# Will this change to a Trainium2 kernel pass its check?

The kernel runs 4 model parts in a row (eva02, gmlpl, whispd, pythia410) on the 8 cores of one Trainium2 chip. It is written with Tile and Bass and kept as a source tree under src/, which a build step joins into one file. The check builds it, runs it in the instruction-level simulator with the race detector on, and compares the outputs with a reference. The source before the change passes.

## The change

~~~diff
--- a/src/eva02/attention.py
+++ b/src/eva02/attention.py
@@ -139,6 +139,5 @@
         self.last = True
         self.urge_rows()
         self.run(self.n + 1 - self.round)
-        warm(self.env, self.s, self.k, 1)
         self.env.fill.put(self.s, len(self.env.fill.first), (7, 6, 1, 0))
 
--- a/src/eva02/ffn.py
+++ b/src/eva02/ffn.py
@@ -81,7 +81,6 @@
             wait(nc.vector, t)
             ready.append(s.dve(nc.vector.tensor_scalar(out=w.hidt[:, j, :], in0=ps, scalar1=p.cols2("g_hid", j), scalar2=p.cols2("b_hid", j), op0=Alu.mult, op1=Alu.add)))
     s.keep(t, w.hid)
-    warm(env, s, k, 2)
     s.keep(ready, w.hidt, *a.homes(banks))
     return ready
 def down_slot(env, s, p, w, i, pair, ready, free=None):
--- a/src/eva02/own.py
+++ b/src/eva02/own.py
@@ -1,15 +1,17 @@
 from concourse.mybir import AluOpType as Alu
 from src.common.arena import BF16
 from src.common.norm import row_apply, row_stats
-from src.common.own import add_rows, seed_rows, sum_rows
+from src.common.own import add_rows, seed_rows
 from src.common.section import wait
 from src.eva02 import config as c
 def high(x):
     return x[:].bitcast(BF16)[:, 1::2]
-def sum_attention(env, s, p, k, w, pair):
-    ps = env.arena.pair(pair, 512, w.own)
-    ticks = sum_rows(env, s, k, ps, w.land, w.n, 16, [(k.ones[:, :w.own], p.brow[0]), (k.ident[:w.own, :w.own], w.xo)])
-    s.keep(ticks[-1], w.land, w.xo, p.brow[0], k.picks[16][0], k.ident, k.ones)
+def seed_attention(env, s, p, k, w, pair):
+    t = seed_rows(env, s, env.arena.pair(pair, 512, w.own), [(k.ones[:, :w.own], p.brow[0]), (k.ident[:w.own, :w.own], w.xo)])
+    s.keep(t, w.xo, p.brow[0], k.ident, k.ones)
+def sum_attention(env, s, k, w, pair):
+    ticks = add_rows(env, s, k, env.arena.pair(pair, 512, w.own), w.land, w.n, 16)
+    s.keep(ticks[-1], w.land, k.picks[16][0])
     return ticks
 def norm_attention(env, s, k, w, pair, ticks, pipe=None):
     nc = env.nc
--- a/src/eva02/steps.py
+++ b/src/eva02/steps.py
@@ -63,7 +63,8 @@
 def own_rows(env, k, p, pipe):
     pair = pipe.take()[0]
     with Section(env, "eva_own_a") as s:
-        ticks = own.sum_attention(env, s, p, k, p.w["a"], pair)
+        own.seed_attention(env, s, p, k, p.w["a"], pair)
+        ticks = own.sum_attention(env, s, k, p.w["a"], pair)
         own.norm_attention(env, s, k, p.w["a"], pair, ticks, pipe.use(s))
 def own_norm(env, k, p, wave, pair):
     with Section(env, f"eva_own_{wave}") as s:
@@ -108,11 +109,8 @@
 def gate_and_sums(env, k, p, pair):
     w = p.w["b"]
     with Section(env, "eva_gate_a") as s:
-        ticks = []
-        def sums():
-            ticks.extend(own.sum_attention(env, s, p, k, w, pair))
-            s.keep(ticks, env.arena.pairs[pair])
-        gate_slots(env, s, k, p, p.w["a"], range(2), beside=sums)
+        gate_slots(env, s, k, p, p.w["a"], range(2), beside=lambda: own.seed_attention(env, s, p, k, w, pair))
+        s.keep(own.sum_attention(env, s, k, w, pair), env.arena.pairs[pair])
 def down(env, k, p, wave, slots=None, idle=0):
     w, pairs = p.w[wave], env.arena.pairs
     slots = range(w.n) if slots is None else slots
@@ -123,7 +121,6 @@
             ps_done, mv = shared_stats.collect(env, s, k, w.st_all, w.mv, w.n, 6, c.EPS)
             s.keep(ps_done, pairs[3])
             env.fill.put(s, 2)
-            warm(env, s, k, 2)
             ready = ffn.norm_hidden(env, s, p, k, w, mv, (4, 5, 6), ps_done)
             s.keep(s.now("act"), p.cols2.cols)
         used = {}
--- a/src/gmlpl/steps.py
+++ b/src/gmlpl/steps.py
@@ -43,8 +43,7 @@
         done = between(s)
         warm(env, s, k, 3)
         wait(env.nc.tensor, done)
-        env.fill.put(s, 3, (7, 3, 2))
-        warm(env, s, k, 1)
+        env.fill.put(s, 4, (7, 3, 2))
         normed = spatial.norm_gate(env, s, p, w, mv)
         mixed = spatial.mix(env, s, p, k, w, (4, 5, 6), normed, ps_done)
         s.keep(mixed, pairs[2], pairs[3], w.u)
--- a/src/schedule.py
+++ b/src/schedule.py
@@ -57,13 +57,13 @@
         m.gather(ea.xn[:], SPREAD, a=16)
     gload.rows(env, g, stream, after=ea.rows)
     with meet(env, "b", eb.land[:]) as m:
-        eva.low(env, e, "a")
         eva.attend(env, pipe)
         m.scatter(eb.part[:], a=16)
     wload.attention_weights(env, w, stream, after=eb.land)
     with meet(env, "a", ea.st_all[:]) as m:
         eva.gate_and_sums(env, k, e, 2)
         m.gather(ea.st_rows[:], STATS)
+    eva.low(env, e, "a")
     with meet(env, "b", eb.rows[:]) as m:
         eva.own_norm(env, k, e, "b", 2)
         m.gather(eb.xn[:], SPREAD, a=16)
@@ -101,7 +101,7 @@
         m.scatter(ga.part[:], a=16)
         whisp.enter_rows(env, k, w, g.bout, 1)
         m.gather(w.y1[:], whisp.TO_ALL)
-        eva.pieces(env, 3, (7, 5))
+        eva.pieces(env, 2, (7, 5))
         gmlp.finish(env, k, g, "a", ea.out, 1)
         m.gather(ga.out[:], TO_DRAM, a=16)
         pload.keys(env, q, stream, pcache.CHUNKS[:3], after=w.xb)
--- a/src/whispd/enter.py
+++ b/src/whispd/enter.py
@@ -1,4 +1,4 @@
-from src.common.own import sum_rows
+from src.common.own import add_rows, seed_rows
 from src.common.section import wait
 from concourse import bass
 from src.whispd import config as c
@@ -9,12 +9,13 @@
 def own_rows(env, s, p, k, bias, pair):
     nc = env.nc
     ps = env.arena.pair(pair, 384, c.OWN)
-    ticks = sum_rows(env, s, k, ps, p.land, 1, c.OWN, [(k.ones[:, :c.OWN], bias), (k.ident[:c.OWN, :c.OWN], p.x0)])
+    seed_rows(env, s, ps, [(k.ones[:, :c.OWN], bias), (k.ident[:c.OWN, :c.OWN], p.x0)])
+    env.fill.put(s, 1)
+    ticks = add_rows(env, s, k, ps, p.land, 1, c.OWN)
     s.keep(ticks[-1], p.land, p.x0, bias, k.picks[c.OWN][0], k.ident, k.ones)
     wait(nc.vector, ticks[0])
     a = s.dve(nc.vector.tensor_copy(p.y1[:, 0:384], ps[:, 0, :]))
     wait(nc.scalar, ticks[1])
     b = s.act(nc.scalar.copy(p.y1[:, 384:768], ps[:, 1, :]))
     s.keep([a, b], p.y1, env.arena.pairs[pair])
-    return [a, b]
 
--- a/src/whispd/steps.py
+++ b/src/whispd/steps.py
@@ -17,7 +17,6 @@
         t = row_norm(env, s, [p.ln[0]], [(p.xb[:], p.xn[:], None)], c.EPS)
         s.keep(t, p.xb, p.xn)
         env.fill.put(s, len(env.fill.left), (7, 5))
-        warm(env, s, k, 2)
 def self_attend(env, k, p):
     with Section(env, "whisp_self") as s:
         ready = turn(env, s, p, k, p.xn, p.ht, (4, 6), "g_a", "b_a", None)
~~~

## Review

The change moves eva.low behind gate_and_sums, splits sum_attention into a seed and an add part, and alters fill counts. This first look asks in what order src/schedule.py runs the phases around the moved call.

~~~text
$ cat -n src/schedule.py | sed -n '1,80p'
1	from concourse import mybir
2	from concourse.mybir import dt
3	from src.common.constants import Constants
4	from src.common.env import Env
5	from src.common.exchange import SPREAD, STATS, meet
6	from src.common.stream import Stream
7	from src.common.warm import Fill
8	from src.eva02 import config as ec
9	from src.eva02 import load as eload
10	from src.eva02 import steps as eva
11	from src.eva02.attention import Pipeline
12	from src.eva02.ffn import LastSlot, normalize
13	from src.eva02.pieces import Pieces as EvaPieces
14	from src.eva02.plan import Plan as EvaPlan
15	from src.gmlpl import config as gc
16	from src.gmlpl import load as gload
17	from src.gmlpl import steps as gmlp
18	from src.gmlpl.enter import OwnNorm
19	from src.gmlpl.pieces import Enter, Pieces as GmlpPieces
20	from src.gmlpl.plan import Plan as GmlpPlan
21	from src.pythia410 import cache as pcache
22	from src.pythia410 import config as pc
23	from src.pythia410 import load as pload
24	from src.pythia410 import steps as pythia
25	from src.pythia410.plan import Plan as PythiaPlan
26	from src.whispd import config as wc
27	from src.whispd import enter as wenter
28	from src.whispd import load as wload
29	from src.whispd import steps as whisp
30	from src.whispd.plan import Plan as WhispPlan
31	from src.whispd.source import Source
32	ZONES = (("const", 1792), ("front", 43520), ("main", 22528), ("wave_a", 33920), ("wave_b", 44288), ("side", 58496), ("link", 8192))
33	ORDERED = {mybir.EngineType.PE, mybir.EngineType.Activation, mybir.EngineType.DVE, mybir.EngineType.Pool}
34	TO_DRAM = "R (b a) d -> S b (R a) d"
35	def program(env, k, stream, e, g, w, q):
36	    ea, eb, ga, gb = e.w["a"], e.w["b"], g.w["a"], g.w["b"]
37	    pipe = Pipeline(env, e, k, 2)
38	    e.cols2.clear(env)
39	    w.cols.clear(env)
40	    eload.first(env, e, stream)
41	    wload.mask(env, w)
42	    eload.second(env, e, stream)
43	    wload.source(env, w, stream)
44	    eva.project(env, k, e)
45	    Source(env, w, k, env.fill)
46	    eload.third(env, e, stream)
47	    wload.ffn_weights(env, w, stream)
48	    with meet(env, "a", ea.land[:]) as m:
49	        eva.attend(env, pipe, 4, turn_over=True)
50	        m.scatter(ea.part[:], a=16)
51	    gload.win(env, g, stream, after=ea.land)
52	    eva.columns(env, k, e.cols2, w.cols, warmers=5)
53	    k.select(env)
54	    with meet(env, "a", ea.rows[:]) as m:
55	        eva.attend(env, pipe, 3)
56	        eva.own_rows(env, k, e, pipe)
57	        m.gather(ea.xn[:], SPREAD, a=16)
58	    gload.rows(env, g, stream, after=ea.rows)
59	    with meet(env, "b", eb.land[:]) as m:
60	        eva.low(env, e, "a")
61	        eva.attend(env, pipe)
62	        m.scatter(eb.part[:], a=16)
63	    wload.attention_weights(env, w, stream, after=eb.land)
64	    with meet(env, "a", ea.st_all[:]) as m:
65	        eva.gate_and_sums(env, k, e, 2)
66	        m.gather(ea.st_rows[:], STATS)
67	    with meet(env, "b", eb.rows[:]) as m:
68	        eva.own_norm(env, k, e, "b", 2)
69	        m.gather(eb.xn[:], SPREAD, a=16)
70	    eva.pieces(env, 3, (7, 6, 0))
71	    with meet(env, "a", ea.land[:]) as m:
72	        eva.down(env, k, e, "a")
73	        m.scatter(ea.part[:], a=16)
74	    eva.gate_and_seeds(env, k, e, 1)
75	    gload.wout(env, g, stream, after=eb.ht)
76	    with meet(env, "a", ga.rows[:], env.y0[0:2]) as m:
77	        eva.finish(env, k, e, "a", 1, OwnNorm(env, ga))
78	        m.gather(ga.xn[:], SPREAD, a=16)
79	        m.gather(ea.out[:], TO_DRAM, a=16)
80	    last = LastSlot(env, e, k, eb, 0)
~~~

The phases are printed: eva.low at line 60 of src/schedule.py runs before the eva.attend of line 61, and the change puts it after line 66. This look asks what src/eva02/steps.py does in gate_and_sums, down and finish after line 80.

~~~text
$ cat -n src/eva02/steps.py | sed -n '81,160p'
81	        s.keep(ready, p.cols2.cols)
82	    else:
83	        for kt in range(c.KT):
84	            g.block(kt)
85	    prime(env, s, k, Act.Silu)
86	    for i in slots:
87	        st = g.activate(i)
88	    if beside:
89	        beside()
90	    if w.n - 1 in slots:
91	        t = shared_stats.turn_out(env, s, k, w.hst, w.st_rows, 6, st, ready)
92	        s.keep(t, pairs[3])
93	def gate(env, k, p, wave, slots, pair_of):
94	    with Section(env, f"eva_gate_{wave}") as s:
95	        gate_slots(env, s, k, p, p.w[wave], slots, pair_of)
96	def gate_and_seeds(env, k, p, pair):
97	    with Section(env, "eva_gate_b") as s:
98	        env.fill.put(s, 1)
99	        gate_slots(env, s, k, p, p.w["b"], [0], extra=lambda: own.seed_ffn(env, s, p, k, p.w["a"], pair, True))
100	def gate_last(env, last):
101	    with Section(env, "eva_gate_last") as s:
102	        last.start(s)
103	        env.rank_on(env.nc.vector)
104	        env.fill.put(s, len(env.fill.left))
105	def finish_last(env, last):
106	    with Section(env, "eva_gate_out") as s:
107	        last.finish(s)
108	def gate_and_sums(env, k, p, pair):
109	    w = p.w["b"]
110	    with Section(env, "eva_gate_a") as s:
111	        ticks = []
112	        def sums():
113	            ticks.extend(own.sum_attention(env, s, p, k, w, pair))
114	            s.keep(ticks, env.arena.pairs[pair])
115	        gate_slots(env, s, k, p, p.w["a"], range(2), beside=sums)
116	def down(env, k, p, wave, slots=None, idle=0):
117	    w, pairs = p.w[wave], env.arena.pairs
118	    slots = range(w.n) if slots is None else slots
119	    with Section(env, f"eva_down_{wave}") as s:
120	        warm(env, s, k, idle)
121	        ready = None
122	        if 0 in slots:
123	            ps_done, mv = shared_stats.collect(env, s, k, w.st_all, w.mv, w.n, 6, c.EPS)
124	            s.keep(ps_done, pairs[3])
125	            env.fill.put(s, 2)
126	            warm(env, s, k, 2)
127	            ready = ffn.norm_hidden(env, s, p, k, w, mv, (4, 5, 6), ps_done)
128	            s.keep(s.now("act"), p.cols2.cols)
129	        used = {}
130	        for i in slots:
131	            used[i] = ffn.down_slot(env, s, p, w, i, i % 2, ready, used.get(i - 2))
132	def collect_hidden(env, k, p, wave):
133	    w = p.w[wave]
134	    with Section(env, f"eva_norm_{wave}") as s:
135	        done, mv = shared_stats.collect(env, s, k, w.st_all, w.mv, w.n, 6, c.EPS)
136	        s.keep(done, env.arena.pairs[3])
137	        s.keep(mv, w.mv)
138	        warm(env, s, k, 4)
139	def finish(env, k, p, wave, pair, norm, idle=0):
140	    w = p.w[wave]
141	    with Section(env, f"eva_out_{wave}") as s:
142	        warm(env, s, k, idle)
143	        if wave == "a":
144	            env.fill.put(s, 1)
145	            ps, ticks = own.sum_ffn(env, s, k, w, pair)
146	            done = own.copy_out(env, s, w, ps, norm.stats(s, ps, ticks, env.arena.pairs[pair]), pair)
147	            norm.apply(s, w.out, done)
148	        else:
149	            own.seed_ffn(env, s, p, k, w, pair, False)
150	            ps, ticks = own.sum_ffn(env, s, k, w, pair)
151	            done = own.add_residual(env, s, w, ps, ticks, pair)
152	            norm.stats(s, w.out[:].rearrange("p (h n) -> p h n", h=2), [done, None], w.out)
153	def store(env, w):
154	    for i in w.slots:
155	        t = c.ORDER[i]
156	        env.nc.sync.dma_start(out=env.outs[0][t * 128:(t + 1) * 128, :], in_=env.y0[i])
~~~

Line 89 of src/eva02/steps.py calls beside before turn_out at line 91, so the seeds stay before turn_out while the additions follow it. This look asks how src/common/own.py builds seed_rows, add_rows and sum_rows, and which waits each one makes.

~~~text
$ cat -n src/common/own.py | sed -n '1,60p'
1	from src.common.section import wait
2	def pick(k, n, b, a=16):
3	    wide, at = k.picks[a]
4	    return wide[:, at - a * b:at - a * b + a * n]
5	def seed_rows(env, s, ps, seeds, free=None):
6	    wait(env.nc.tensor, free)
7	    for h in range(ps.shape[1]):
8	        for i, (lhs, rhs) in enumerate(seeds):
9	            mm = env.nc.tensor.matmul(ps[:, h, :], lhsT=lhs, rhs=rhs[:, h * ps.shape[2]:(h + 1) * ps.shape[2]], start=i == 0, stop=False)
10	    return s.pe(mm)
11	def add_rows(env, s, k, ps, land, n, a, fresh=False):
12	    ticks = []
13	    for h in range(ps.shape[1]):
14	        for b in range(n):
15	            mm = env.nc.tensor.matmul(ps[:, h, :], lhsT=pick(k, n, b, a), rhs=land[:, b, h * ps.shape[2]:(h + 1) * ps.shape[2]], start=fresh and b == 0, stop=b == n - 1)
16	        ticks.append(s.pe(mm))
17	    return ticks
18	def sum_rows(env, s, k, ps, land, n, a, seeds):
19	    seed_rows(env, s, ps, seeds)
20	    return add_rows(env, s, k, ps, land, n, a)
~~~

The keep calls of the sections were seen but not their meaning. This look asks what Section in src/common/section.py records on keep and which waits follow from it.

~~~text
$ cat -n src/common/section.py | sed -n '1,80p'
1	from collections import namedtuple
2	Tick = namedtuple("Tick", "line n")
3	class Line:
4	    def __init__(self, tc, name, step=1):
5	        self.sem, self.step, self.n = tc.alloc_semaphore(name), step, 0
6	    def mark(self, inst):
7	        inst.then_inc(self.sem, self.step)
8	        self.n += self.step
9	        return Tick(self, self.n)
10	    @property
11	    def now(self):
12	        return Tick(self, self.n)
13	def flat(ticks):
14	    for t in ticks:
15	        if isinstance(t, (list, tuple)) and not isinstance(t, Tick):
16	            yield from flat(t)
17	        elif t is not None:
18	            yield t
19	def wait(engine, *ticks):
20	    top = {}
21	    for t in flat(ticks):
22	        if t.n > top.get(t.line, 0):
23	            top[t.line] = t.n
24	    for line, n in top.items():
25	        engine.wait_ge(line.sem, n)
26	class Section:
27	    def __init__(self, env, name):
28	        self.env, self.name, self.done = env, name, {}
29	        self.lines, self.kept, self.used, self.primed = env.lines, {}, {}, None
30	    def __enter__(self):
31	        for line in self.lines.values():
32	            line.n = 0
33	        self.guard = self.env.tc.tile_critical(name=self.name, done=self.done)
34	        self.guard.__enter__()
35	        return self
36	    def __exit__(self, *error):
37	        if error[0] is None:
38	            self.env.fill.settle(self)
39	            for (_, line), (tensor, n) in self.kept.items():
40	                self.done.setdefault((line.sem, n), []).append(tensor[:])
41	            for line in self.lines.values():
42	                if line.n:
43	                    self.done.setdefault((line.sem, line.n), [])
44	        return self.guard.__exit__(*error)
45	    def pe(self, inst):
46	        return self.lines["pe"].mark(inst)
47	    def act(self, inst):
48	        return self.lines["act"].mark(inst)
49	    def dve(self, inst):
50	        return self.lines["dve"].mark(inst)
51	    def pool(self, inst):
52	        return self.lines["pool"].mark(inst)
53	    def now(self, name):
54	        return self.lines[name].now
55	    def keep(self, ticks, *tensors):
56	        for tick in flat([ticks]):
57	            for tensor in tensors:
58	                key = tensor.name, tick.line
59	                if tick.n > self.kept.get(key, (None, 0))[1]:
60	                    self.kept[key] = tensor, tick.n
~~~

The norm_attention function of src/eva02/own.py was only partly shown by the diff. This look asks which tiles low reads and writes and what norm_attention leaves for it.

~~~text
$ cat -n src/eva02/own.py | sed -n '1,70p'
1	from concourse.mybir import AluOpType as Alu
2	from src.common.arena import BF16
3	from src.common.norm import row_apply, row_stats
4	from src.common.own import add_rows, seed_rows, sum_rows
5	from src.common.section import wait
6	from src.eva02 import config as c
7	def high(x):
8	    return x[:].bitcast(BF16)[:, 1::2]
9	def sum_attention(env, s, p, k, w, pair):
10	    ps = env.arena.pair(pair, 512, w.own)
11	    ticks = sum_rows(env, s, k, ps, w.land, w.n, 16, [(k.ones[:, :w.own], p.brow[0]), (k.ident[:w.own, :w.own], w.xo)])
12	    s.keep(ticks[-1], w.land, w.xo, p.brow[0], k.picks[16][0], k.ident, k.ones)
13	    return ticks
14	def norm_attention(env, s, k, w, pair, ticks, pipe=None):
15	    nc = env.nc
16	    ps = env.arena.pair(pair, 512, w.own)
17	    t = row_stats(env, s, w.ln, [(ps[:, h, :], ticks[h]) for h in range(2)], c.EPS)
18	    if pipe:
19	        pipe.maximum(pipe.round + 1)
20	    for h in range(2):
21	        wait(nc.scalar, w.ln.read[h])
22	        copied = s.act(nc.scalar.copy(w.x1[:, h * 512:(h + 1) * 512], ps[:, h, :]))
23	    if pipe:
24	        env.fill.put(s, 2, (7, 4))
25	        pipe.exponential(pipe.round + 1)
26	        pipe.ahead = True
27	    done = row_apply(env, s, w.ln, w.xn[:], w.x1[:], [t, copied])
28	    s.keep(copied, env.arena.pairs[pair])
29	    s.keep(done, w.xn, w.x1)
30	def low(env, s, w):
31	    t = s.pool(env.nc.gpsimd.tensor_tensor(out=w.xo[:], in0=w.x1[:], in1=high(w.x1), op=Alu.subtract))
32	    s.keep(t, w.x1, w.xo)
33	def seed_ffn(env, s, p, k, w, pair, whole):
34	    eye = k.ident[:w.own, :w.own]
35	    seeds = [(k.ones[:, :w.own], p.brow[1])] + [(eye, high(w.x1)), (eye, w.xo)] * whole
36	    t = seed_rows(env, s, env.arena.pair(pair, 512, w.own), seeds)
37	    s.keep(t, p.brow[1], k.ones, env.arena.pairs[pair])
38	    if whole:
39	        s.keep(t, w.x1, w.xo, k.ident)
40	def sum_ffn(env, s, k, w, pair):
41	    ps = env.arena.pair(pair, 512, w.own)
42	    ticks = add_rows(env, s, k, ps, w.land, w.n, 16)
43	    s.keep(ticks[-1], w.land, k.picks[16][0])
44	    return ps, ticks
45	def add_residual(env, s, w, ps, ticks, pair):
46	    for h in range(2):
47	        cols = slice(h * 512, (h + 1) * 512)
48	        wait(env.nc.vector, ticks[h])
49	        t = s.dve(env.nc.vector.tensor_tensor(out=w.out[:, cols], in0=ps[:, h, :], in1=w.x1[:, cols], op=Alu.add))
50	    s.keep(t, w.out, w.x1, env.arena.pairs[pair])
51	    return t
52	def copy_out(env, s, w, ps, ready, pair):
53	    for h in range(2):
54	        wait(env.nc.scalar, ready[h])
55	        copied = s.act(env.nc.scalar.copy(w.out[:, h * 512:(h + 1) * 512], ps[:, h, :]))
56	    s.keep(copied, w.out, env.arena.pairs[pair])
57	    return copied
~~~

The fill queue gets different counts and warm calls are removed. This look asks how Fill, warm and prime in src/common/warm.py work and which banks and waits they use.

~~~text
$ cat -n src/common/warm.py | sed -n '1,80p'
1	from src.common.section import wait
2	BANK = 7
3	def warm(env, s, k, n):
4	    if not n:
5	        return None
6	    from_ident = k.ident[:].unsqueeze(1).to_broadcast([128, 4, 128])
7	    wait(env.nc.tensor, s.used.get(BANK))
8	    for _ in range(n):
9	        mm = env.nc.tensor.matmul(env.arena.bank(BANK), lhsT=k.ident[:], rhs=from_ident, start=True, stop=True)
10	    t = s.pe(mm)
11	    s.keep(t, k.ident, *env.arena.homes([BANK]))
12	    return t
13	def prime(env, s, k, func):
14	    wait(env.nc.scalar, s.primed)
15	    s.primed = s.act(env.nc.scalar.activation(out=k.prime[:], in_=k.ones[:, :1], func=func))
16	    s.keep(s.primed, k.prime, k.ones)
17	class Fill:
18	    def __init__(self, env):
19	        self.env, self.first, self.left, self.held = env, [], [], []
20	    def add(self, work, needs=False):
21	        self.left.append((work, needs))
22	    def urge(self, work):
23	        self.first.append((work, False))
24	    def put(self, s, n=1, banks=(BANK,), hold=False):
25	        found = bool(self.first or self.left)
26	        for i in range(min(n, len(self.first) + len(self.left))):
27	            bank = banks[i % len(banks)]
28	            work, needs = (self.first or self.left).pop(0)
29	            self.settle(s, None if needs else bank)
30	            wait(self.env.nc.tensor, *(s.used.values() if needs else [s.used.get(bank)]))
31	            body = work(s, bank)
32	            next(body)
33	            self.held.append((bank, body))
34	            if not hold:
35	                self.settle(s, bank)
36	        return found
37	    def settle(self, s, bank=None):
38	        for held in [h for h in self.held if bank in (None, h[0])]:
39	            self.held.remove(held)
40	            try:
41	                next(held[1])
42	            except StopIteration as stop:
43	                s.used[held[0]] = stop.value
44	                s.keep(stop.value, *self.env.arena.homes([held[0]]))
~~~

Fill in src/common/warm.py pops urged works first and the others in the order added, so the changed counts shift which piece runs in which section; warm only writes bank 7. Pair and bank numbers such as pair 2 and bank 7 were printed without their mapping. This look asks how src/common/arena.py maps pairs and homes onto banks and tiles.

~~~text
$ cat -n src/common/arena.py | sed -n '1,60p'
1	from concourse import mybir
2	BF16, F32, U8 = mybir.dt.bfloat16, mybir.dt.float32, mybir.dt.uint8
3	WIDTH = {BF16: 2, F32: 4, U8: 1}
4	BASE = 16512
5	TOP = 229312
6	HOME = (0, 0, 1, 1, 2, 2, 3, 4)
7	class Zone:
8	    def __init__(self, nc, name, start, end):
9	        self.nc, self.name, self.start, self.end, self.at, self.high = nc, name, start, end, start, start
10	    def take(self, name, shape, dtype=BF16):
11	        size = WIDTH[dtype]
12	        for n in shape[1:]:
13	            size *= n
14	        size = (size + 31) // 32 * 32
15	        assert self.at + size <= self.end, f"zone {self.name}: {name} needs {size} bytes, {self.end - self.at} left"
16	        tensor = self.nc.alloc_sbuf_tensor_at(name, list(shape), dtype, offset=self.at)
17	        self.at += size
18	        self.high = max(self.high, self.at)
19	        return tensor
20	    def rewind(self, to=None):
21	        self.at = self.start if to is None else to
22	class Arena:
23	    def __init__(self, nc, zones):
24	        self.nc = nc
25	        assert nc.sbuf_base <= BASE
26	        self.slab = nc.alloc_sbuf_tensor("arena", [128, TOP - nc.sbuf_base], U8)
27	        at, self.zones = BASE, {}
28	        for name, size in zones:
29	            self.zones[name] = Zone(nc, name, at, at + size)
30	            at += size
31	        assert at <= TOP, f"zones reach {at - TOP} bytes past the end"
32	        self.pairs = [nc.alloc_psum_tensor(f"banks{i}", [128, 1 + (i < 3), 512], F32) for i in range(5)]
33	    def __getitem__(self, name):
34	        return self.zones[name]
35	    def homes(self, banks):
36	        return [self.pairs[i] for i in sorted({HOME[b] for b in banks})]
37	    def bank(self, i, n=512, rows=128):
38	        return self.pairs[HOME[i]][:rows, i % 2 if i < 6 else 0, :n]
39	    def bank16(self, i, n=1024, rows=128):
40	        return self.pairs[HOME[i]][:].bitcast(BF16)[:rows, i % 2 if i < 6 else 0, :n]
41	    def pair(self, i, n=512, rows=128):
42	        return self.pairs[i][:rows, :, :n]
~~~

The lines of src/common/arena.py put bank 7 alone in its home. The two warm calls of eva_down with a count of 2 go, and warm kept k.ident. This look asks how src/eva02/ffn.py uses banks in Gate and norm_hidden, and which engines read them.

~~~text
$ cat -n src/eva02/ffn.py | sed -n '1,80p'
1	from concourse.mybir import AluOpType as Alu
2	from concourse.mybir import ActivationFunctionType as Act
3	from src.common import shared_stats
4	from src.common.section import wait
5	from src.common.warm import prime, warm
6	from src.eva02 import config as c
7	class Gate:
8	    def __init__(self, env, s, p, k, w, pair_of, free=None):
9	        self.env, self.s, self.p, self.w, self.pair_of, self.done = env, s, p, w, pair_of, {}
10	        nc = env.nc
11	        for i, pair in pair_of.items():
12	            for g in range(2):
13	                nc.tensor.matmul(env.arena.pair(pair, c.FF)[:, g, :], lhsT=k.ones[:], rhs=p.bgu[:, g, :], start=True, stop=False)
14	        s.keep(s.now("pe"), k.ones)
15	    def part(self, i, kt):
16	        nc, p, w = self.env.nc, self.p, self.w
17	        ps = self.env.arena.pair(self.pair_of[i], c.FF)
18	        for g in range(2):
19	            mm = nc.tensor.matmul(ps[:, g, :], lhsT=w.ht[:, kt, i * 128:(i + 1) * 128], rhs=p.wgu[:, kt, g, :], start=False, stop=kt == c.KT - 1)
20	        if kt == c.KT - 1:
21	            self.done[i] = self.s.pe(mm)
22	            self.s.keep(self.done[i], w.ht, p.wgu, p.bgu)
23	    def block(self, kt, ready=None):
24	        wait(self.env.nc.tensor, ready)
25	        first, *rest = self.pair_of
26	        self.part(first, kt)
27	        for i in rest:
28	            for j in (kt,) if kt < c.KT - 2 else (c.KT - 2, c.KT - 1) if kt == c.KT - 1 else ():
29	                self.part(i, j)
30	    def silu(self, i):
31	        nc, p, s = self.env.nc, self.p, self.s
32	        wait(nc.scalar, self.done.get(i))
33	        t = s.act(nc.scalar.activation(out=p.silu[i % 2][:], in_=self.env.arena.pair(self.pair_of[i], c.FF)[:, 0, :], func=Act.Silu))
34	        s.keep(t, p.silu[i % 2])
35	        return t
36	    def multiply(self, i, silu):
37	        nc, p, w, s = self.env.nc, self.p, self.w, self.s
38	        ps = self.env.arena.pair(self.pair_of[i], c.FF)
39	        wait(nc.vector, silu)
40	        hid = s.dve(nc.vector.tensor_tensor(out=w.hid[:, i, :], in0=ps[:, 1, :], in1=p.silu[i % 2][:], op=Alu.mult))
41	        wait(nc.vector, hid)
42	        st = s.dve(nc.vector.bn_stats(out=w.hst[:, i, :], in_=w.hid[:, i, :]))
43	        s.keep(hid, self.env.arena.pairs[self.pair_of[i]], p.silu[i % 2])
44	        s.keep(st, w.hid, w.hst)
45	        return st
46	    def activate(self, i):
47	        return self.multiply(i, self.silu(i))
48	class LastSlot:
49	    def __init__(self, env, p, k, w, pair):
50	        self.env, self.p, self.k, self.w, self.pair, self.i = env, p, k, w, pair, w.n - 1
51	    def start(self, s):
52	        self.gate = Gate(self.env, s, self.p, self.k, self.w, {self.i: self.pair})
53	        for kt in range(c.KT):
54	            self.gate.block(kt)
55	        prime(self.env, s, self.k, Act.Silu)
56	        s.keep([self.gate.done[self.i], self.gate.silu(self.i)], self.env.arena.pairs[self.pair])
57	    def finish(self, s):
58	        self.gate.s = s
59	        st = self.gate.multiply(self.i, None)
60	        s.keep(shared_stats.turn_out(self.env, s, self.k, self.w.hst, self.w.st_rows, 6, st), self.env.arena.pairs[3])
61	def normalize(env, s, w, mv_ready):
62	    wait(env.nc.vector, mv_ready)
63	    for i in range(w.n):
64	        t = s.dve(env.nc.vector.tensor_scalar(out=w.hid[:, i, :], in0=w.hid[:, i, :], scalar1=w.mv[:, i, 0:1], scalar2=w.mv[:, i, 1:2], op0=Alu.subtract, op1=Alu.mult))
65	    s.keep(t, w.mv, w.hid)
66	    return t
67	def norm_hidden(env, s, p, k, w, mv_ready, banks, free=None):
68	    nc, a = env.nc, env.arena
69	    t = normalize(env, s, w, mv_ready)
70	    wait(nc.tensor, t, free)
71	    ready = []
72	    for j in range(c.FFK):
73	        ps = a.bank16(banks[j], w.n * 128, c.FFW)
74	        for i in range(w.n):
75	            tr = nc.tensor.transpose(ps[:, i * 128:(i + 1) * 128], w.hid[:, i, j * c.FFW:(j + 1) * c.FFW], k.ident[:])
76	        t = s.pe(tr)
77	        if j == 1:
78	            wait(nc.scalar, t)
79	            ready.append(s.act(nc.scalar.activation(out=w.hidt[:, j, :], in_=ps, func=Act.Identity, scale=p.cols2("g_hid", j), bias=p.cols2("b_hid", j))))
80	        else:
~~~

norm_hidden transposes with k.ident and, without its warm call, does not keep it. The call at line 91 of src/eva02/steps.py now falls between seeds and additions. This look asks which banks and tiles turn_out and collect of src/common/shared_stats.py use and what they wait on.

~~~text
$ cat -n src/common/shared_stats.py | sed -n '1,60p'
1	from src.common.norm import STATS, power
2	from src.common.section import wait
3	def turn_out(env, s, k, st, rows, bank, ready, free=None):
4	    nc = env.nc
5	    n = st.shape[1] * STATS
6	    ps = env.arena.bank(bank, 128, n)
7	    wait(nc.tensor, ready, free)
8	    turned = s.pe(nc.tensor.transpose(ps, st[:].rearrange("p n s -> p (n s)"), k.ident32[:]))
9	    s.keep(turned, st, k.ident32)
10	    wait(nc.vector, turned)
11	    t = s.dve(nc.vector.tensor_copy(rows[:], ps))
12	    s.keep(t, rows)
13	    return t
14	def collect(env, s, k, everyone, mv, n, bank, eps, free=None):
15	    nc = env.nc
16	    cols = n * STATS
17	    ps = env.arena.bank(bank, 8 * cols).rearrange("p (r s) -> p r s", r=8)
18	    wait(nc.tensor, free)
19	    for r in range(8):
20	        tr = nc.tensor.transpose(ps[:, r, :], everyone[:, r, :], k.ident32[:cols, :cols])
21	    t = s.pe(tr)
22	    s.keep(t, everyone, k.ident32)
23	    wait(nc.vector, t)
24	    for i in range(n):
25	        t = s.dve(nc.vector.bn_aggr(out=mv[:, i, :], in_=ps[:, :, i * STATS:(i + 1) * STATS]))
26	    done = power(env, s, mv[:, :, 1], eps, k.power[:].to_broadcast([128, n]), t)
27	    s.keep(done, k.power)
28	    return t, done
~~~

Open hazards: an unkept k.ident in eva_down, pair 2 between seed and addition, eva.low moved. Whether k.ident may go unkept also hangs on what the pieces keep. This look asks what docs says about done of a critical section and tensors left out of it.

~~~text
$ grep -rnE 'tile_critical|critical section|done=' docs
(library or docs, not printed)
~~~

Pieces of the Source class stand in the queue when eva_down takes two. This look asks in what order they stand in src/whispd/source.py, and which tensors each keeps.

~~~text
$ cat -n src/whispd/source.py | sed -n '1,60p'
1	from concourse.mybir import ActivationFunctionType as Act
2	from src.common.section import wait
3	from src.whispd import config as c
4	class Source:
5	    def __init__(self, env, p, k, fill):
6	        self.env, self.nc, self.p, self.k = env, env.nc, p, k
7	        for kt in range(c.KT):
8	            fill.add(lambda s, bank, kt=kt: self.turn(s, bank, kt))
9	        for g in range(len(c.GROUPS)):
10	            for h in range(2):
11	                fill.add(lambda s, bank, g=g, h=h: self.keys(s, bank, g, h), needs=g + h == 0)
12	        for i in range(c.ST):
13	            fill.add(lambda s, bank, i=i: self.values(s, bank, i))
14	    def turn(self, s, bank, kt):
15	        nc, p = self.nc, self.p
16	        ps = self.env.arena.bank16(bank, c.SRC)
17	        for i in range(c.ST):
18	            tr = nc.tensor.transpose(ps[:, i * 128:(i + 1) * 128], p.mem[:, i, kt * 128:(kt + 1) * 128], self.k.ident[:])
19	        t = s.pe(tr)
20	        yield
21	        wait(nc.scalar, t)
22	        u = s.act(nc.scalar.copy(p.memt[:, kt, :], ps))
23	        s.keep(t, p.mem, self.k.ident)
24	        s.keep(u, p.memt)
25	        return u
26	    def keys(self, s, bank, g, h):
27	        nc, p, (x, m) = self.nc, self.p, c.GROUPS[g]
28	        ps, cols = self.env.arena.bank(bank, 384, m), slice(h * 384, (h + 1) * 384)
29	        for kt in range(c.KT):
30	            mm = nc.tensor.matmul(ps, lhsT=p.wckv[:, kt, 0, x:x + m], rhs=p.memt[:, kt, cols], start=kt == 0, stop=kt == c.KT - 1)
31	        t = s.pe(mm)
32	        yield
33	        wait(nc.scalar, t)
34	        u = s.act(nc.scalar.activation(out=p.ckt[g][:, cols], in_=ps, func=Act.Identity, bias=p.cols(f"b_ck{g}")))
35	        s.keep(t, p.wckv, p.memt)
36	        s.keep(u, p.ckt[g], p.cols.cols)
37	        return u
38	    def values(self, s, bank, i):
39	        nc, p = self.nc, self.p
40	        ps = self.env.arena.bank(bank, c.COLS)
41	        nc.tensor.matmul(ps, lhsT=self.k.ones[:], rhs=p.bv[:, 1, :], start=True, stop=False)
42	        for kt in range(c.KT):
43	            mm = nc.tensor.matmul(ps, lhsT=p.memt[:, kt, i * 128:(i + 1) * 128], rhs=p.wckv[:, kt, 1, :], start=False, stop=kt == c.KT - 1)
44	        t = s.pe(mm)
45	        yield
46	        wait(nc.scalar, t)
47	        u = s.act(nc.scalar.copy(p.cv[:, i, :], ps))
48	        s.keep(t, p.memt, p.wckv, self.k.ones, p.bv)
49	        s.keep(u, p.cv)
50	        return u
~~~

src/whispd/source.py keeps k.ident in turn but not in keys or values, and warm keeps it at line 11 of src/common/warm.py. The grep in docs pointed to lines 118 to 160 of the Tile page. This look asks what Tile does with a tensor that done leaves out.

~~~text
$ cat -n docs/trainium-docs/programming-models/02-tile.md | sed -n '116,166p'
(library or docs, not printed)
~~~

Line 160 of the Tile page says that a section whose done leaves out a tensor placed by hand keeps its drains with a warning, and that an access to that tensor waits for all earlier work. The effect of those drains across collectives is weighed as open. Does the changed kernel pass the check?

## Verdict

1. The change splits seeds from additions, moves eva.low, drops warm calls and shifts fill pieces.
2. Pair 2: turn_out (shared_stats.py 3-13) uses bank 6, which arena.py 6 puts in pair 3, so it misses the open sums in pair 2. The additions follow the seeds on PE and are kept for pairs[pair]. Closed.
3. eva.low writes ea.xo from x1 (own.py 30-32). The reader seed_ffn runs at schedule.py 74, after the new place. Section edges order it. Closed for this order.
4. Heaviest risk: eva_down loses the two warm calls that kept k.ident (warm.py 11), while ffn.py 75 still reads it. Source.keys and values do not keep it. By the Tile page, line 160, this keeps drains with a warning and makes the access wait for all earlier work, so it stays ordered. A cycle through a collective was not excluded; open, weighed as unlikely.
5. Most likely the kernel passes.

Forecast: passes.

## The check

~~~text
tile_stack_eva02_gmlpl_whispd_pythia410.py: 50 modules, 2705 lines
Relative error of output 0 in the simulator: 5.331e-03
Relative error of output 1 in the simulator: 6.434e-03
Relative error of output 2 in the simulator: 7.829e-03
Relative error of output 3 in the simulator: 8.284e-03
1 passed
~~~

## What the pass rests on

The check passed with all four outputs close to the reference, so k.ident left out of eva_down does not fail it. The fourth piece of gmlp_mix, down_half 0, now shares a section with the three turns that write eb.hidt. Does the needs flag at line 12 of src/eva02/pieces.py carry that order?

With four pieces in gmlp_mix on banks 7, 3 and 2, down_half 0 follows the three turn_hidden pieces inside one section, where the order between the pieces rests on the kernel's own waits. Its needs flag makes Fill.put wait on PE for all values of s.used, so for the ACT writes of eb.hidt in all three turns. Without it PE waits for bank 7 alone, which is the tick of turn 0; the matmuls for j of 1 and 2 then read eb.hidt without order against ACT. The kernel should fail with a race on e_hidt_b or a read of unwritten bytes.

~~~diff
--- a/src/eva02/pieces.py
+++ b/src/eva02/pieces.py
@@ -9,7 +9,7 @@
             fill.add(lambda s, bank, j=j: self.turn_hidden(s, bank, j))
         for i in range(self.w.n):
             for h in range(2):
-                fill.add(lambda s, bank, i=i, h=h: self.down_half(s, bank, i, h), needs=i + h == 0)
+                fill.add(lambda s, bank, i=i, h=h: self.down_half(s, bank, i, h))
     def turn_hidden(self, s, bank, j):
         nc, p, w = self.nc, self.p, self.w
         ps = self.env.arena.bank16(bank, w.n * 128, c.FFW)
~~~

The build succeeds and the simulator stops with a data race between PE reading e_hidt_b and ACT writing it in gmlp_mix_a, or with an uninitialized read of e_hidt_b there.

~~~text
tile_stack_eva02_gmlpl_whispd_pythia410.py: 50 modules, 2705 lines
E   concourse.bass_interp.WorkerRaceCondition: Worker process crashed during simulation: 1 (exit code 1), 2 (exit code 1), 3 (exit code 1), 4 (exit code 1), 5 (exit code 1), 6 (exit code 1), 7 (exit code 1), 8 (exit code 1)
E   Worker 1 raised bass_rust.RaceCondition: Single-core race (core 0)
E   READ(timed_kernel/e_hidt_b_207) without proper synchronization with prior op WRITE(timed_kernel/e_hidt_b_207) which is Activation instruction #98, but this READ is only synchronized with Activation instructions through #97.
E   Prior Instruction I-2097 : ACT Activation wait:S[line_pe]>=144 out=[dt.bfloat16@timed_kernel/e_hidt_b_207_set+384:[[1152, 112], [1, 384]]] in=[dt.bfloat16@banks1_set+1024:[[2048, 112], [1, 384]], dt.float32@timed_kernel/e2_cols_153_set+20:[[22, 112], [1, 1]], dt.float32@timed_kernel/e2_cols_153_set+17:[[22, 112], [1, 1]], 0] func=ActivationFunctionType.Identity  update:S[line_act]++1 layer=timed_kernel
E   Current Instruction I-2105 :  PE Matmult out=[dt.float32@banks4_set:[[512, 128], [1, 512]]] in=[dt.bfloat16@timed_kernel/e_wdown_147_set+1024:[[3072, 112], [1, 512]], dt.bfloat16@timed_kernel/e_hidt_b_207_set+384:[[1152, 112], [1, 128]]] start_tensor_calc=False stop_tensor_calc=False tile_size=(128, 128) tile_position=(0, 0)  layer=timed_kernel
E   Prior WRITE AP: PhysicalAccessPattern(ap=[[1152, 112], [1, 384]], offset=384, dtype=dt.bfloat16, dynamic_ap_info=None, memref='timed_kernel/e_hidt_b_207', memsetref='timed_kernel/e_hidt_b_207_set', shape_register=None, bass_ap=None)
E   Current READ AP: PhysicalAccessPattern(ap=[[1152, 112], [1, 128]], offset=384, dtype=dt.bfloat16, dynamic_ap_info=None, memref='timed_kernel/e_hidt_b_207', memsetref='timed_kernel/e_hidt_b_207_set', shape_register=None, bass_ap=None)
E   Shadow view of prior WRITE:1149
E   Shadow view of current READ:1150
E   Prior Instruction Traceback:
E     File "test_sim_stack_eva02_gmlpl_whispd_pythia410.py", line 1161, in test_tile_stack_eva02_gmlpl_whispd_pythia410
E       _rtest()
E     File "test_sim_stack_eva02_gmlpl_whispd_pythia410.py", line 867, in test_tile_stack_eva02_gmlpl_whispd_pythia410
E       _ret = tile_stack_eva02_gmlpl_whispd_pythia410_kernel(tc, ins, outs)
E     File "src/main.py:9, in tile_stack_eva02_gmlpl_whispd_pythia410_kernel
E       schedule__run(tc, ins, outs)
E     File "src/schedule.py:174, in schedule__run
E       schedule__program(env, k, stream, e, g, w, q)
E     File "src/schedule.py:98, in schedule__program
E       gmlpl_steps__mix(env, k, g, lambda s: eva02_ffn__normalize(env, s, eb, None))
E     File "src/gmlpl/steps.py:46, in gmlpl_steps__mix
E       env.fill.put(s, 4, (7, 3, 2))
E     File "src/common/warm.py:35, in put
E       self.settle(s, bank)
E     File "src/common/warm.py:41, in settle
E       next(held[1])
E     File "src/eva02/pieces.py:21, in turn_hidden
E       u = s.act(nc.scalar.activation(out=w.hidt[:, j, :], in_=ps, func=eva02_pieces__Act.Identity, scale=p.cols2("g_hid", j), bias=p.cols2("b_hid", j)))
E   Current Instruction Traceback:
E     File "test_sim_stack_eva02_gmlpl_whispd_pythia410.py", line 1161, in test_tile_stack_eva02_gmlpl_whispd_pythia410
E       _rtest()
E     File "test_sim_stack_eva02_gmlpl_whispd_pythia410.py", line 867, in test_tile_stack_eva02_gmlpl_whispd_pythia410
E       _ret = tile_stack_eva02_gmlpl_whispd_pythia410_kernel(tc, ins, outs)
E     File "src/main.py:9, in tile_stack_eva02_gmlpl_whispd_pythia410_kernel
E       schedule__run(tc, ins, outs)
E     File "src/schedule.py:174, in schedule__run
E       schedule__program(env, k, stream, e, g, w, q)
E     File "src/schedule.py:98, in schedule__program
E       gmlpl_steps__mix(env, k, g, lambda s: eva02_ffn__normalize(env, s, eb, None))
E     File "src/gmlpl/steps.py:46, in gmlpl_steps__mix
...
E     File "src/eva02/pieces.py:29, in down_half
E       mm = nc.tensor.matmul(ps, lhsT=w.hidt[:, j, i * 128:(i + 1) * 128], rhs=p.wdown[:, j, cols], start=j == 0, stop=j == eva02_config__FFK - 1)
E   caused by RuntimeError: in instruction I-2105: OpDebugInfo(OpDebugInfoData { op_name: None, tensorizer_id: None, filename: Some("tile_stack_eva02_gmlpl_whispd_pythia410.py"), lineno: Some(693), bass_funcname: Some("eva02_pieces__Pieces.down_half"), kernel_name: Some("test_tile_stack_eva02_gmlpl_whispd_pythia410:timed_kernel"), 
E   (The other workers' errors are in this exception's `raised`, and on stderr.)
1 failed
~~~

## Why

The change puts a fourth piece, down_half 0, into gmlp_mix_a behind three turn_hidden pieces on banks 7, 3 and 2. Its matmuls on PE read e_hidt_b, which ACT writes in those turns. The needs flag, already at line 12 of src/eva02/pieces.py, makes Fill.put in src/common/warm.py wait on PE for every tick in s.used. The changed kernel passed with it; without it, the race detector reported RaceCondition on e_hidt_b: the read at offset 384 was synchronized with ACT through instruction 97, while the write was 98. These runs do not isolate the split seeds, the moved eva.low, the removed warm calls or the other shifted pieces. Where down_half 0 shared a section with turns on other banks, waiting for all their ticks held, and waiting for its own bank's tick alone raced.

Read before the verdict: src/schedule.py:1-80, src/eva02/steps.py:81-160, src/common/own.py:1-60, src/common/section.py:1-80, src/eva02/own.py:1-70, src/common/warm.py:1-80, src/common/arena.py:1-60, src/eva02/ffn.py:1-80, src/common/shared_stats.py:1-60, src/whispd/source.py:1-60, docs/trainium-docs/programming-models/02-tile.md:116-166.
